# Will this change to a Trainium2 kernel pass its check?

The kernel runs 3 model parts in a row (ditl, santa, persimmon) on the 8 cores of one Trainium2 chip. It is written with Tile and Bass and kept as a source tree under src/, which a build step joins into one file. The check builds it, runs it in the instruction-level simulator with the race detector on, and compares the outputs with a reference. The source before the change passes.

## The change

~~~diff
--- a/src/persimmon/keys.py
+++ b/src/persimmon/keys.py
@@ -1,23 +1,17 @@
-from src.common.groups import Groups
-from src.common.section import section
 from src.common.types import BF16
-def turn(env, m, ns, which, banks):
-    nc, a, c = env.nc, env.arena, env.consts
-    with section(env, "c_keys", which) as s:
-        groups = Groups(env, s, banks)
-        for n in ns:
-            kr = env.stream.get(f"c_k{n // 4}")
-            pair = kr[:, 2 * (n % 4) : 2 * (n % 4) + 2, :]
-            def matmuls(bank):
-                for i in range(8):
-                    last = nc.tensor.transpose(bank.bitcast(BF16)[:, i * 128 : (i + 1) * 128], pair[:, i // 4, (i % 4) * 128 : (i % 4 + 1) * 128], c.ident[:])
-                return last
-            eng, up, copy = ((nc.vector, s.dve, nc.vector.tensor_copy), (nc.scalar, s.act, nc.scalar.copy))[n % 2 and n < 11]
-            groups.run(matmuls, (eng, up, lambda bank: [copy(pair.rearrange("p g f -> p (g f)"), bank.bitcast(BF16))]))
-            if n % 4 == 3 or n == ns[-1]:
-                for up in (s.pe, s.dve, s.act):
-                    s.free(up, kr)
-        s.free(s.pe, c.ident)
-        s.free(s.dve, *a.banks(*banks))
-        s.free(s.act, *a.banks(*banks))
+def units(env, s, groups, ns):
+    nc, c = env.nc, env.consts
+    for n in ns:
+        kr = env.stream.get(f"c_k{n // 4}")
+        pair = kr[:, 2 * (n % 4) : 2 * (n % 4) + 2, :]
+        def matmuls(bank):
+            for i in range(8):
+                last = nc.tensor.transpose(bank.bitcast(BF16)[:, i * 128 : (i + 1) * 128], pair[:, i // 4, (i % 4) * 128 : (i % 4 + 1) * 128], c.ident[:])
+            return last
+        eng, up, copy = ((nc.vector, s.dve, nc.vector.tensor_copy), (nc.scalar, s.act, nc.scalar.copy))[n % 2 and n < 11]
+        bank = env.arena.psum[groups.banks[groups.at % len(groups.banks)]]
+        groups.run(matmuls, (eng, up, lambda bank: [copy(pair.rearrange("p g f -> p (g f)"), bank.bitcast(BF16))]))
+        s.free(up, kr, bank)
+        s.free(s.pe, kr)
+    s.free(s.pe, c.ident)
 
--- a/src/persimmon/layer.py
+++ b/src/persimmon/layer.py
@@ -1,4 +1,6 @@
 from src.common import consts, exchange
+from src.common.groups import Groups
+from src.common.section import section
 from src.persimmon import keys, ln, out, plan, prepare, proj, scores, softmax, values, weights
 from src.persimmon import rotate as turns
 def load(env):
@@ -10,7 +12,14 @@
     prepare.coefficients(env, env.persimmon)
     consts.ready_pool(env)
 def turn_keys(env, ns, which, banks=(6, 7, 4, 5)):
-    keys.turn(env, env.persimmon, ns, which, banks)
+    with section(env, "c_keys", which) as s:
+        keys.units(env, s, Groups(env, s, banks), ns)
+def turn_last_keys(env, ns, banks):
+    units, groups = iter(ns), []
+    def step(s, n):
+        groups or groups.append(Groups(env, s, banks))
+        keys.units(env, s, groups[0], [next(units) for _ in range(n)])
+    return step
 def load_projection(env, i):
     weights.projection(env, i)
 def load_values(env, js):
--- a/src/santa/attention.py
+++ b/src/santa/attention.py
@@ -94,7 +94,7 @@
         env.nc.tensor.wait_ge(a.s.act.sem, a.weighed[N - 1])
         products.run(a.s, 12)
     half(env, m, 1, 0, {1: values, N + 3: project})
-def other(env, m, second):
+def other(env, m, second, keys):
     def queries(a):
         for h in range(2):
             a.queries = qkv.queries(env, m, a.s, 0, h, 4 + h)
@@ -106,9 +106,7 @@
     def turn(a):
         a.nc.tensor.wait_ge(a.s.dve.sem, a.s.dve.n)
         second.turn(a.s, env.gains)
-    def keep_warm(a):
-        for _ in range(2):
-            warm.one(env, 3)
-        a.s.free(a.s.pe, env.consts.ones, env.consts.blocks)
-    half(env, m, 0, 1, {-1: queries, 1: keep_warm, 2: keep_warm, 3: keep_warm, 4: lambda a: out.add(env, m, a.s, 1, 0, env.ditl.y, 1), 5: norm, 7: lambda a: second.level(a.s), N + 3: turn})
+    half(env, m, 0, 1, {
+        -1: queries, 1: lambda a: keys(a.s, 2), 2: lambda a: keys(a.s, 2), 3: lambda a: out.add(env, m, a.s, 1, 0, env.ditl.y, 1),
+        4: norm, 6: lambda a: second.level(a.s), 8: turn})
 
--- a/src/santa/layer.py
+++ b/src/santa/layer.py
@@ -44,10 +44,11 @@
             give(cc, 3, m, 1, i)
         env.stream.behind(*(getattr(m, f"po1{n}") for n in range(4)))
         weights.up(env, range(4))
+        weights.down(env, (0, 1))
     at = {name: env.pack_b.at[name][0] for name in env.pack_b.at}
     env.b_up, env.gains = at["b_up"], (at["g_m"], at["b_m"])
     gains, one, two = env.gains, ln.Second(env, m, 1, c.power3), ln.Second(env, m, 0, c.power4)
-    attention.other(env, m, one)
+    attention.other(env, m, one, persimmon.turn_last_keys(env, range(4), (1, 3)))
     landing = [getattr(m, f"zo0{n}")[:] for n in range(4)] + [m.h2s1a[:], m.h2s1b[:], m.h2s0[:], env.y0_all[:, :, :]]
     with tc.collective(replica_groups=ALL, shared_outs=landing, sems=6) as cc:
         exchange.gather(cc, 2, m.h2s1a[:], m.h21a[:], "R p k i -> S p R k i")
@@ -55,12 +56,11 @@
         exchange.gather(cc, 5, m.h2s1b[:], m.h21b[:], "R p k i -> S p R k i")
         out.products(env, out.Products(env, m, 0, (4, 5, 6, 7)), 12, 0)
         persimmon.coefficients(env)
-        persimmon.turn_keys(env, range(4), 1, (0, 1))
         out.add_bias(env, m, 1, 2, hold_pool=True)
         for i in range(4):
             give(cc, 0, m, 0, i)
         env.stream.behind(*(getattr(m, f"po0{n}") for n in range(4)))
-        weights.down(env, range(4))
+        weights.down(env, (2, 3))
         warm.up(env, 2, 7, 0)
         ffn.up_first(env, m, env.b_up)
         env.stream.pause()
--- a/src/santa/plan.py
+++ b/src/santa/plan.py
@@ -24,10 +24,10 @@
     "v": ([128, 6, 128], BF16, A + 34 * KB),
     "p": ([128, 3, 768], BF16, A + 18 * KB),
     "pt": ([128, 2, 768], BF16, A + 24 * KB),
-    "mixq": ([128, 2, 128], BF16, A + 52 * KB),
-    "nm": ([128, 12], F32, A + 52 * KB + 512),
-    "sums": ([128, 12], F32, A + 52 * KB + 576),
-    "rec": ([128, 12], F32, A + 52 * KB + 640),
+    "mixq": ([128, 2, 128], BF16, A + 67 * KB),
+    "nm": ([128, 12], F32, A + 67 * KB + 512),
+    "sums": ([128, 12], F32, A + 67 * KB + 576),
+    "rec": ([128, 12], F32, A + 67 * KB + 640),
     "mix0": ([128, 2, 384], BF16, A + 3 * KB + 512),
     "mix1": ([128, 2, 384], BF16, A + 2 * KB),
     "pairs32": ([128, 128], F32, A + 27 * KB),
~~~

## Review

The diff moves the transposes of key units 0 to 3 into attention.other and indexes groups.banks and groups.at by hand. What do banks, at and run mean in that class, and when does a bank get reused?

~~~text
$ cat -n src/common/groups.py | sed -n '1,40p'
1	class Groups:
2	    def __init__(self, env, s, banks):
3	        self.env, self.s, self.banks, self.at = env, s, banks, 0
4	        self.freed = {b: None for b in banks}
5	    def run(self, matmuls, *outs):
6	        b = self.banks[self.at % len(self.banks)]
7	        self.at += 1
8	        for count, n in self.freed[b] or ():
9	            self.env.nc.tensor.wait_ge(count.sem, n)
10	        bank = self.env.arena.bank(b)
11	        n = self.s.pe.up(matmuls(bank))
12	        self.freed[b] = []
13	        for engine, count, f in outs:
14	            engine.wait_ge(self.s.pe.sem, n)
15	            for inst in f(bank):
16	                count.up(inst)
17	            self.freed[b].append((count, count.n))
18	        return bank
~~~

Groups.run takes banks[at % len], waits for the earlier readers of that bank within the same group only, and calls env.arena.bank(b) (src/common/groups.py lines 6 to 10). The changed keys.py reads env.arena.psum before run. Around attention.py's hunks, which steps hold which banks, and what does half do at each number?

~~~text
$ cat -n src/santa/attention.py | sed -n '1,80p'
1	from src.common import warm
2	from src.common.section import section
3	from src.common.types import ACT, AX, BF16, MAX
4	from src.santa import out, qkv
5	ITEMS = [(t, h) for t in (5, 4, 3, 2, 1, 0) for h in (0, 1)]
6	N = 6
7	class Attention:
8	    def __init__(self, env, m, s, g):
9	        self.env, self.m, self.s, self.nc, self.c, self.first = env, m, s, env.nc, env.consts, N * (1 - g)
10	        zero = [0] * (N + 5)
11	        self.maxed, self.weighed, self.turned, self.out, self.mixed, self.normed, self.back, self.last = (list(zero) for _ in range(8))
12	        self.values = self.queries = 0
13	    def item(self, i):
14	        return ITEMS[self.first + i]
15	    def column(self, t, i):
16	        return t[:, self.first + i : self.first + i + 1]
17	    def scores(self, i):
18	        nc, m, s, c, (t, h) = self.nc, self.m, self.s, self.c, self.item(i)
19	        pair, n = self.env.arena.bank(2 * (i % 2), 2), (t + 1) * 128
20	        q = m.q[:, h, t * 128 : (t + 1) * 128]
21	        nc.tensor.wait_ge(s.act.sem, max(self.weighed[i - 2], self.queries))
22	        for lo in range(0, n, 512):
23	            hi, bank = min(lo + 512, n), pair[:, lo // 512, :]
24	            last = nc.tensor.matmul(bank[:, : hi - lo], q, m.kt[:, lo:hi], start=True, stop=hi < n)
25	        last = nc.tensor.matmul(bank[:, n - 128 - lo : n - lo], c.ident[:], c.causal_t[:], start=False, stop=True)
26	        nc.vector.wait_ge(s.pe.sem, s.pe.up(last))
27	        flat = pair.rearrange("p b f -> p (b f)")[:, :n]
28	        self.maxed[i] = s.dve.up(nc.vector.tensor_reduce(out=self.column(m.nm, i), in_=flat, axis=AX, op=MAX, negate=True))
29	        nc.scalar.wait_ge(s.dve.sem, self.maxed[i])
30	        nc.scalar.wait_ge(s.pe.sem, self.turned[i - 3])
31	        self.weighed[i] = s.act.up(nc.scalar.activation(m.p[:, i % 3, :n], flat, ACT.Exp, bias=self.column(m.nm, i), accum_out=self.column(m.sums, i)))
32	    def turn(self, i):
33	        nc, m, s, c, n = self.nc, self.m, self.s, self.c, (self.item(i)[0] + 1) * 128
34	        bank = self.env.arena.bank(4 + i % 2).bitcast(BF16)
35	        nc.tensor.wait_ge(s.act.sem, self.weighed[i])
36	        nc.tensor.wait_ge(s.dve.sem, self.out[i - 2])
37	        for j in range(0, n, 128):
38	            last = nc.tensor.transpose(bank[:, j : j + 128], m.p[:, i % 3, j : j + 128], c.ident[:])
39	        self.turned[i] = s.pe.up(last)
40	        nc.vector.wait_ge(s.act.sem, self.weighed[i])
41	        s.dve.up(nc.vector.reciprocal(self.column(m.rec, i), self.column(m.sums, i)))
42	        nc.vector.wait_ge(s.pe.sem, self.turned[i])
43	        self.out[i] = s.dve.up(nc.vector.tensor_copy(m.pt[:, i % 2, :n], bank[:, :n]))
44	    def mix(self, i):
45	        nc, m, s, t = self.nc, self.m, self.s, self.item(i)[0]
46	        bank = self.env.arena.bank(6 + i % 2)[:, 0:128]
47	        nc.tensor.wait_ge(s.dve.sem, max(self.out[i], self.last[i - 2], self.values))
48	        for j in range(t + 1):
49	            last = nc.tensor.matmul(bank, m.pt[:, i % 2, j * 128 : (j + 1) * 128], m.v[:, j, :], start=j == 0, stop=j == t)
50	        self.mixed[i] = s.pe.up(last)
51	        nc.scalar.wait_ge(s.pe.sem, self.mixed[i])
52	        nc.scalar.wait_ge(s.dve.sem, self.out[i])
53	        self.normed[i] = s.act.up(nc.scalar.activation(m.mixq[:, i % 2, :], bank, ACT.Copy, scale=self.column(m.rec, i)))
54	    def finish(self, i):
55	        nc, m, s, c, (t, h) = self.nc, self.m, self.s, self.c, self.item(i)
56	        bank = self.env.arena.bank(6 + i % 2).bitcast(BF16)[:, 512:640]
57	        nc.tensor.wait_ge(s.act.sem, self.normed[i])
58	        self.back[i] = s.pe.up(nc.tensor.transpose(bank, m.mixq[:, i % 2, :], c.ident[:]))
59	        nc.vector.wait_ge(s.pe.sem, self.back[i])
60	        mix, full = (m.mix0, m.mix1)[t // 3], self.env.arena.bank(6 + i % 2).bitcast(BF16)
61	        first = 8 * (t % 3)
62	        for j in range(3):
63	            us = [u for u in range(first, first + 8) if u % 3 == j]
64	            at, n = 512 + 16 * (us[0] - first), len(us)
65	            src = full[:, at : at + 48 * n].rearrange("p (u i) -> p u i", i=48)[:, :, 0:16]
66	            dst = mix[:, h, 128 * j + 16 * (us[0] // 3) :][:, 0 : 16 * n].rearrange("p (u i) -> p u i", i=16)
67	            self.last[i] = s.dve.up(nc.vector.tensor_copy(dst, src))
68	        if i == N - 1:
69	            s.free(s.dve, mix)
70	def half(env, m, g, which, between):
71	    c = env.consts
72	    with section(env, f"b_attention{g}", which) as s:
73	        a = Attention(env, m, s, g)
74	        between.get(-1, lambda a: None)(a)
75	        for i in range(N + 4):
76	            for step, at in ((a.scores, i), (a.turn, i - 2), (a.mix, i - 3), (a.finish, i - 4)):
77	                if 0 <= at < N:
78	                    step(at)
79	            between.get(i, lambda a: None)(a)
80	        banks = env.arena.banks
~~~

What do arena.bank, banks and psum do in the arena file, and is a psum entry replaced when bank is called?

~~~text
$ cat -n src/common/arena.py | sed -n '1,60p'
1	from src.common.types import F32, KB, P
2	SLAB = 207 * KB
3	BANK = 512
4	class Arena:
5	    def __init__(self, nc, stack):
6	        self.nc = nc
7	        self.base = -(-nc.sbuf_base // 32) * 32
8	        self.slab = stack.enter_context(nc.sbuf_tensor("slab", [P, SLAB // 4], F32))
9	        assert nc.sbuf_base == self.base + SLAB
10	        pairs = [nc.alloc_psum_tensor(f"pair{i}", [P, 2, BANK], F32) for i in range(2)]
11	        self.psum = [pairs[0], pairs[0], pairs[1], pairs[1], *(nc.alloc_psum_tensor(f"bank{i}", [P, 1, BANK], F32) for i in range(4, 8))]
12	    def place(self, name, shape, dtype, at):
13	        size = 4 if dtype == F32 else 2
14	        for d in shape[1:]:
15	            size *= d
16	        assert at % 32 == 0 and at + size <= SLAB, (name, at, size)
17	        return self.nc.alloc_sbuf_tensor_at(name, list(shape), dtype, offset=self.base + at)
18	    def table(self, layer, rows):
19	        out = Table()
20	        for name, (shape, dtype, at) in rows.items():
21	            setattr(out, name, self.place(f"{layer}_{name}", shape, dtype, at))
22	        return out
23	    def bank(self, i, n=1):
24	        return self.psum[i][:, :, :] if n == 2 else self.psum[i][:, i % 2 if i < 4 else 0, :]
25	    def banks(self, *which):
26	        return list({id(self.psum[i]): self.psum[i] for i in which}.values())
27	class Table:
28	    pass
~~~

Arena line 11 makes banks 0 and 1 one tile and banks 2 and 3 another, so the keys' banks 1 and 3 share tiles with the score pairs of attention.py line 19, while half's item widths at g=0 decide which halves are used. Which engines free which tiles at the end of half, and what do the callbacks in other do at each step?

~~~text
$ cat -n src/santa/attention.py | sed -n '70,114p'
70	def half(env, m, g, which, between):
71	    c = env.consts
72	    with section(env, f"b_attention{g}", which) as s:
73	        a = Attention(env, m, s, g)
74	        between.get(-1, lambda a: None)(a)
75	        for i in range(N + 4):
76	            for step, at in ((a.scores, i), (a.turn, i - 2), (a.mix, i - 3), (a.finish, i - 4)):
77	                if 0 <= at < N:
78	                    step(at)
79	            between.get(i, lambda a: None)(a)
80	        banks = env.arena.banks
81	        s.free(s.pe, m.q, m.kt, m.v, m.p, m.pt, m.mixq, c.ident, c.causal_t)
82	        s.free(s.dve, *banks(4, 5, 6, 7), at=a.last[N - 1])
83	        s.free(s.act, *banks(6, 7), at=a.normed[N - 1])
84	        s.free(s.dve, m.v, m.sums, m.rec, m.pt, *banks(0, 2))
85	        s.free(s.act, m.q, m.p, m.nm, m.sums, m.rec, m.mixq, *banks(0, 2))
86	def later(env, m, products):
87	    def values(a):
88	        a.values = qkv.values(env, m, a.s, 6)
89	        for _ in range(4):
90	            warm.one(env, 7)
91	        a.s.free(a.s.pe, env.consts.ones, env.consts.blocks)
92	    def project(a):
93	        env.nc.tensor.wait_ge(a.s.dve.sem, a.last[N - 1])
94	        env.nc.tensor.wait_ge(a.s.act.sem, a.weighed[N - 1])
95	        products.run(a.s, 12)
96	    half(env, m, 1, 0, {1: values, N + 3: project})
97	def other(env, m, second):
98	    def queries(a):
99	        for h in range(2):
100	            a.queries = qkv.queries(env, m, a.s, 0, h, 4 + h)
101	        a.s.free(a.s.pe, m.xs0, m.wf)
102	        a.s.free(a.s.act, m.bias)
103	    def norm(a):
104	        out.add(env, m, a.s, 1, 1, env.ditl.y, 3)
105	        second.spread(a.s)
106	    def turn(a):
107	        a.nc.tensor.wait_ge(a.s.dve.sem, a.s.dve.n)
108	        second.turn(a.s, env.gains)
109	    def keep_warm(a):
110	        for _ in range(2):
111	            warm.one(env, 3)
112	        a.s.free(a.s.pe, env.consts.ones, env.consts.blocks)
113	    half(env, m, 0, 1, {-1: queries, 1: keep_warm, 2: keep_warm, 3: keep_warm, 4: lambda a: out.add(env, m, a.s, 1, 0, env.ditl.y, 1), 5: norm, 7: lambda a: second.level(a.s), N + 3: turn})
~~~

The diff moves out.add from callback 4 to callback 3, and persimmon keys now share the section with it. What banks, semaphores and tiles do out.add and its neighbours in src/santa/out.py use, and what do they wait on?

~~~text
$ cat -n src/santa/out.py | sed -n '1,75p'
1	from src.common import bias
2	from src.common.section import section
3	from src.common.types import ADD
4	ORDER = (0, 2, 1, 3)
5	def load(env, m):
6	    halves = [env.ins[name][h : h + 1024] for name in ("santa_b_o", "santa_b_down") for h in (0, 1024)]
7	    bias.load(env.nc.sync, m.brow, halves)
8	def build(env, m):
9	    nc, c = env.nc, env.consts
10	    nc.vector.memset(m.zeros[:], 0.0)
11	    for lo in (0, 64):
12	        rows = slice(lo, lo + 64)
13	        wide = lambda t: t[rows, rows].unsqueeze(1).broadcast_to([64, 2, 64])
14	        nc.vector.tensor_scalar_mul(m.pairs32[rows].rearrange("p (b f) -> p b f", b=2), wide(c.ident32), 0.5)
15	        nc.vector.tensor_copy(m.pairs16[rows].rearrange("p (b f) -> p b f", b=2), wide(c.ident))
16	class Products:
17	    def __init__(self, env, m, g, banks):
18	        self.env, self.m, self.g, self.banks, self.at, self.busy = env, m, g, banks, 0, {}
19	    def run(self, s, n, dve=True):
20	        nc, m, g, w, mix = self.env.nc, self.m, self.g, self.env.stream.get("b_o"), (self.m.mix0, self.m.mix1)[self.g]
21	        for _ in range(n):
22	            nb, j, b = ORDER[self.at // 3], self.at % 3, self.banks[self.at % len(self.banks)]
23	            count, value, before = self.busy.get(b, (None, 0, None))
24	            if before is s:
25	                nc.tensor.wait_ge(count.sem, value)
26	            bank, part = self.env.arena.bank(b), getattr(m, f"po{g}{nb}")
27	            for h in range(2):
28	                last = nc.tensor.matmul(bank, mix[:, h, 128 * j : 128 * j + 128], w[:, h, 512 * nb : 512 * nb + 512], start=h == 0, stop=h == 1)
29	            eng, count, copy = ((nc.scalar, s.act, nc.scalar.copy), (nc.vector, s.dve, nc.vector.tensor_copy))[self.at % 2 and dve]
30	            eng.wait_ge(s.pe.sem, s.pe.up(last))
31	            self.busy[b] = (count, count.up(copy(part[:, j, :], bank)), s)
32	            s.free(count, part)
33	            self.at += 1
34	        s.free(s.pe, mix, w)
35	    def free_own(self, s):
36	        for b in self.banks:
37	            count, value, section = self.busy.get(b, (None, 0, None))
38	            if section is s:
39	                s.free(count, self.env.arena.psum[b], at=value)
40	def products(env, p, n, which):
41	    with section(env, "b_out", which) as s:
42	        p.run(s, n)
43	        p.free_own(s)
44	def add(env, m, s, g, pair, x, b):
45	    nc, c = env.nc, env.consts
46	    ps, own, cols = env.arena.bank(b), slice(64 * g, 64 * g + 64), slice(512 * pair, 512 * pair + 512)
47	    nc.tensor.matmul(ps, m.pairs16[own], x[own, cols], start=True, stop=False, skip_group_check=True)
48	    halves = [(h, slice(64 * h, 64 * h + 48)) for h in range(2)]
49	    for h, rows in halves:
50	        nc.tensor.matmul(ps[rows], c.ones[32 * h : 32 * h + 1, 0:48], m.brow[32 * h : 32 * h + 1, cols], start=False, stop=False, skip_group_check=True)
51	    zs = [getattr(m, f"zo{g}{pair + 2 * h}") for h in range(2)]
52	    for t in range(3):
53	        for h, rows in halves:
54	            last = nc.tensor.matmul(ps[rows], c.fold[:, t, :], zs[h][:, t, :], start=False, stop=t == 2, skip_group_check=True)
55	    nc.vector.wait_ge(s.pe.sem, s.pe.up(last))
56	    n = s.dve.up(nc.vector.bn_stats(out=work(m, g)[:, 6 * pair : 6 * pair + 6], in_=ps))
57	    nc.scalar.wait_ge(s.dve.sem, n)
58	    x1 = (m.x10, m.x11)[g]
59	    s.act.up(nc.scalar.copy(x1[:, cols], ps))
60	    s.free(s.pe, m.pairs16, x, m.brow, c.ones, c.fold, *zs)
61	    s.free(s.dve, m.work)
62	    s.free(s.act, x1, *env.arena.banks(b))
63	def work(m, g):
64	    return m.work[:, 32 * g : 32 * g + 32]
65	def sums(env, m, g, pair, x, which, b):
66	    with section(env, "b_x1", which) as s:
67	        add(env, m, s, g, pair, x, b)
68	def add_bias(env, m, g, first, hold_pool=False):
69	    nc, a, c, x1 = env.nc, env.arena, env.consts, (m.x10, m.x11)[g]
70	    with section(env, "b_bd", 0) as s:
71	        for pair in range(2):
72	            b, cols = first + pair, slice(512 * pair, 512 * pair + 512)
73	            for h in range(2):
74	                p = slice(64 + 32 * h, 65 + 32 * h)
75	                last = nc.tensor.matmul(a.bank(b)[64 * h : 64 * h + 64], c.ones[p, 0:64], m.brow[p, cols], start=True, stop=True)
~~~

out.add (src/santa/out.py lines 44 to 62) has no PE wait before its line 47 write to bank 1, and keys unit 2 is read there by DVE; attention.py's mix(0) waits only for out[0]. Open hazards: bank 1 and 3 ordering, mixq's bytes at A + 67 KB, the c_k0 stream and down weights order, repeated frees. Does section, imported at line 2, add hidden waits, and what do frees do?

~~~text
$ cat -n src/common/section.py | sed -n '1,70p'
1	from contextlib import contextmanager
2	ENGINES = ("pe", "act", "dve", "pool", "sp")
3	class Count:
4	    def __init__(self, sem):
5	        self.sem, self.n = sem, 0
6	    def up(self, inst, by=1):
7	        inst.then_inc(self.sem, by)
8	        self.n += by
9	        return self.n
10	class Section:
11	    def __init__(self, sems, done):
12	        self.done = done
13	        for name, sem in zip(ENGINES, sems):
14	            setattr(self, name, Count(sem))
15	    def free(self, count, *tensors, at=None):
16	        self.done.setdefault((count.sem, count.n if at is None else at), []).extend(t[:] for t in tensors)
17	@contextmanager
18	def section(env, name, which=0):
19	    done = {}
20	    s = Section(env.sems[which], done)
21	    with env.tc.tile_critical(name=name, done=done):
22	        yield s
23	        for e in ENGINES:
24	            c = getattr(s, e)
25	            if c.n:
26	                done.setdefault((c.sem, c.n), [])
~~~

The diff moves mixq, nm, sums and rec from A + 52 KB to A + 67 KB. Which tiles of the santa plan lie across A + 67 KB to A + 67 KB + 688, and which tiles lay at A + 52 KB?

~~~text
$ cat -n src/santa/plan.py | sed -n '1,75p'
1	from src.common.types import BF16, F32, KB
2	A = 4 * KB
3	T = A + 196 * KB
4	SLOTS = [A + (100 + 8 * i) * KB for i in range(12)]
5	TABLE = {
6	    "wf": ([128, 8, 512], BF16, A + 44 * KB),
7	    "ga": ([128, 2, 2, 8], BF16, A + 58 * KB + 512),
8	    "ga32": ([128, 2, 2, 8], F32, A + 58 * KB + 576),
9	    "fold": ([128, 2, 256], F32, A + 59 * KB),
10	    "rows": ([44, 128], BF16, A + 43 * KB),
11	    "cols": ([128, 44], F32, T + 6688),
12	    "bias": ([128, 4], F32, T + 6880),
13	    "work": ([128, 64], F32, A + 8 * KB),
14	    "brow": ([128, 1024], BF16, A),
15	    "xn": ([128, 1024], BF16, A + 6 * KB),
16	    **{f"xt{g}": ([128, 8, 48], BF16, A + 40 * KB + 768 * g) for g in range(2)},
17	    "xs0": ([128, 8, 8, 48], BF16, A + 12 * KB),
18	    "xs1": ([128, 8, 8, 48], BF16, A + 18 * KB),
19	    "kv": ([128, 2, 96], BF16, A + 42 * KB),
20	    "kvs": ([128, 8, 2, 96], BF16, A + 64 * KB),
21	    "q": ([128, 2, 768], BF16, A + 28 * KB),
22	    "kt": ([128, 768], BF16, A + 31 * KB),
23	    "vt": ([128, 768], BF16, A + 32 * KB + 512),
24	    "v": ([128, 6, 128], BF16, A + 34 * KB),
25	    "p": ([128, 3, 768], BF16, A + 18 * KB),
26	    "pt": ([128, 2, 768], BF16, A + 24 * KB),
27	    "mixq": ([128, 2, 128], BF16, A + 52 * KB),
28	    "nm": ([128, 12], F32, A + 52 * KB + 512),
29	    "sums": ([128, 12], F32, A + 52 * KB + 576),
30	    "rec": ([128, 12], F32, A + 52 * KB + 640),
31	    "mix0": ([128, 2, 384], BF16, A + 3 * KB + 512),
32	    "mix1": ([128, 2, 384], BF16, A + 2 * KB),
33	    "pairs32": ([128, 128], F32, A + 27 * KB),
34	    "pairs16": ([128, 128], BF16, A + 27 * KB + 512),
35	    "zeros": ([1, 128], BF16, A + 27 * KB + 768),
36	    **{f"po1{i}": ([128, 3, 512], BF16, SLOTS[5 + i // 2] + i % 2 * 3 * KB) for i in range(4)},
37	    **{f"po0{i}": ([128, 3, 512], BF16, A + (18, 21, 28, 31)[i] * KB) for i in range(4)},
38	    **{f"zo{g}{i}": ([128, 3, 512], BF16, SLOTS[8 + 2 * g + i // 2] + i % 2 * 3 * KB) for g in range(2) for i in range(4)},
39	    "x11": ([128, 1024], F32, A + 12 * KB),
40	    "x10": ([128, 1024], F32, A + 16 * KB),
41	    "xn21": ([128, 1024], BF16, A + 36 * KB),
42	    "xn20": ([128, 1024], BF16, A + 2 * KB),
43	    "h21a": ([128, 10, 48], BF16, A + 24 * KB),
44	    "h21b": ([128, 6, 48], BF16, A + 24 * KB + 960),
45	    "h20": ([128, 16, 48], BF16, A + 25 * KB + 512),
46	    "h2s1a": ([128, 8, 10, 48], BF16, A + 40 * KB),
47	    "h2s1b": ([128, 8, 6, 48], BF16, A + 47 * KB + 512),
48	    "h2s0": ([128, 8, 16, 48], BF16, A + 52 * KB),
49	    **{f"hid{g}{i}": ([128, 2, 384], BF16, A + (28 + 6 * g) * KB + 1536 * i) for g in range(2) for i in range(4)},
50	    **{f"part1{i}": ([128, 3, 512], BF16, (A + 20 * KB, SLOTS[11], SLOTS[11] + 3 * KB)[i]) for i in range(3)},
51	    **{f"part0{i}": ([128, 3, 512], BF16, A + (52 + 3 * i) * KB) for i in range(4)},
52	    **{f"z{i}": ([128, 3, 512], BF16, A + (64 + 3 * i) * KB) for i in range(4)},
53	    "ya": ([128, 512], BF16, A + 5 * KB),
54	    "yb": ([128, 512], BF16, A + 6 * KB),
55	    **{f"yo{i}": ([128, 512], BF16, SLOTS[3] + i * KB) for i in range(4)},
56	}
~~~

The diff puts weights.down for (0, 1) earlier and reads c_k0 through env.stream.get in keys.units inside the attention section. Where is class Stream set across src/, and where are its get, load, behind and pause called?

~~~text
$ grep -rnE 'c_k|b_down|b_up|stream\.(behind|pause|start|get|load|put)|class Stream|KB\b.*67' src
src/ditl/layer.py:19:    for name in ("b_mod", "b_up"):
src/ditl/layer.py:21:    bias.load(nc.sync, m.brow, [env.ins[name][:] for name in ("ditl_b_o", "ditl_b_down")])
src/ditl/layer.py:41:        pack.out(nc, m.bmod[:], "b_mod", "b_up")
src/ditl/layer.py:47:        env.stream.behind(m.xt)
src/ditl/layer.py:65:    env.stream.behind(m.mix0, m.mix1)
src/ditl/plan.py:14:    "bmod": ([128, 80], F32, A + 8 * KB + 672),
src/ditl/mod.py:20:    nc, c, n, w = env.nc, env.consts, TILES[part], env.stream.get(f"a_mod{part}")
src/ditl/weights.py:4:    env.stream.load(f"a_mod{part}", [128, cols.stop - cols.start], lambda t: [(t[:], env.ins["ditl_w_mod"][:, cols])], slot=(0, 6)[part])
src/ditl/weights.py:7:        env.stream.load(f"a_{name}{j}", [128, 4, 1024], lambda t, j=j: [(t[:], tiled(env.ins[f"ditl_w_{name}"], 4 * j, 4))], slot=slots[j])
src/ditl/weights.py:9:    env.stream.load("a_qkv", [128, 3, 8, 128], lambda t: [(t[:, i], env.ins[f"ditl_w_{n}"].rearrange("(p k) c -> p k c", k=8)) for i, n in enumerate("qkv")], slot=2)
src/ditl/weights.py:15:        env.stream.load(f"a_up{j}", [128, 8, 512], lambda t, part=part: [(t[:], tiled(env.ins["ditl_w_up"], 0, 8, part))], slot=(10, 11, 0, 1, 2, 3, 4, 5)[j])
src/ditl/ffn.py:13:            ps, w, hid = a.bank(4 + j % 4), env.stream.get(f"a_up{j}"), hidden(m)[j // 2]
src/ditl/ffn.py:37:            w = env.stream.get(f"a_down{k // 4}")
src/ditl/ffn.py:46:                s.free(s.pe, env.stream.get(f"a_down{k // 4}"))
src/ditl/ffn.py:53:        s.free(s.pe, *hidden(m), m.brow, c.ones, *(env.stream.get(f"a_down{j}") for j in (6, 7)))
src/ditl/qkv.py:15:    nc, a, c, w = env.nc, env.arena, env.consts, env.stream.get("a_qkv")
src/ditl/out.py:16:    ws = [env.stream.get(f"a_o{j}") for j in range(2)]
src/main.py:13:        "santa_w_up": (None, EIGHT), "santa_b_up": (EIGHT,), "santa_w_down": (EIGHT, None),
src/common/stream.py:6:class Stream:
src/santa/layer.py:37:        env.stream.behind(m.xt0, m.kv)
src/santa/layer.py:45:        env.stream.behind(*(getattr(m, f"po1{n}") for n in range(4)))
src/santa/layer.py:48:    env.b_up, env.gains = at["b_up"], (at["g_m"], at["b_m"])
src/santa/layer.py:62:        env.stream.behind(*(getattr(m, f"po0{n}") for n in range(4)))
src/santa/layer.py:65:        ffn.up_first(env, m, env.b_up)
src/santa/layer.py:66:        env.stream.pause()
src/santa/layer.py:72:        ffn.up(env, m, 1, 2, env.b_up, two.level)
src/santa/layer.py:73:        env.stream.pause()
src/santa/layer.py:77:        ffn.up(env, m, 1, 3, env.b_up)
src/santa/layer.py:78:        env.stream.pause()
src/santa/layer.py:102:        ffn.up(env, m, 0, 0, env.b_up)
src/santa/layer.py:103:        stream.pause()
src/santa/layer.py:109:        ffn.up(env, m, 0, 1, env.b_up)
src/santa/layer.py:110:        stream.pause()
src/santa/layer.py:114:        ffn.up(env, m, 0, 2, env.b_up, persimmon.level(env))
src/santa/layer.py:115:        stream.pause()
src/santa/layer.py:119:        ffn.up(env, m, 0, 3, env.b_up)
src/santa/layer.py:120:        stream.pause()
src/santa/layer.py:121:        stream.behind(c.h, c.hp)
src/santa/fold.py:10:    for name in ("b_q", "b_k", "b_v", "b_up", "g_m", "b_m"):
src/santa/fold.py:14:    nc, wkv, wq = env.nc, env.stream.get("b_kv"), env.stream.get("b_q")
(64 lines in all)
~~~

Section.free files tensors in done under (semaphore, count) pairs, and section opens a tile_critical with that done. The plan puts kvs (8*2*96*2 = 3072 bytes) at 64 to 67 KB, so mixq at 67 KB begins where it ends, and z1 lies at 67 KB; the grep named layer.py lines. What order do collectives, loads and sections take in santa/layer.py around the attention?

~~~text
$ cat -n src/santa/layer.py | sed -n '20,82p'
20	    zs = [getattr(m, f"zo{g}{n}")[:] for n in out.ORDER[i - 1 : i + 1]] if i % 2 else None
21	    exchange.scatter(cc, slot + i // 2, getattr(m, f"zo{g}{nb}")[:], getattr(m, f"po{g}{nb}")[:], "R (S i) t f -> S (R i) t f", i=16, wait=i % 2 == 1, acquire=zs)
22	def attention_half(env):
23	    tc, m, x, c = env.tc, env.santa, env.ditl.y, env.consts
24	    landing = [m.xs0[:], m.xs1[:], m.kvs[:]] + [getattr(m, f"zo1{n}")[:] for n in range(4)]
25	    with tc.collective(replica_groups=ALL, shared_outs=landing, sems=5) as cc:
26	        warm.up(env, 2, 7)
27	        ln.first(env, m, x)
28	        exchange.gather(cc, 0, m.xs1[:], m.xt1[:], "R p k i -> S p R k i")
29	        env.pack_b.out(env.nc, m.cols[:], "b_q", "b_m")
30	        fold.bias_out(env, m)
31	        qkv.keys_values(env, m)
32	        exchange.settle(env, m.xt1)
33	        exchange.gather(cc, 1, m.kvs[:], m.kv[:], "R p k t -> S p R k t")
34	        exchange.gather(cc, 2, m.xs0[:], m.xt0[:], "R p k i -> S p R k i")
35	        out.load(env, m)
36	        persimmon.load(env)
37	        env.stream.behind(m.xt0, m.kv)
38	        persimmon_weights.keys(env, (0,))
39	        persimmon.turn_keys(env, range(4, 12), 0)
40	        warm.up(env, 2, 3, 1)
41	        qkv.later(env, m)
42	        attention.later(env, m, out.Products(env, m, 1, (0, 1, 2, 3)))
43	        for i in range(4):
44	            give(cc, 3, m, 1, i)
45	        env.stream.behind(*(getattr(m, f"po1{n}") for n in range(4)))
46	        weights.up(env, range(4))
47	    at = {name: env.pack_b.at[name][0] for name in env.pack_b.at}
48	    env.b_up, env.gains = at["b_up"], (at["g_m"], at["b_m"])
49	    gains, one, two = env.gains, ln.Second(env, m, 1, c.power3), ln.Second(env, m, 0, c.power4)
50	    attention.other(env, m, one)
51	    landing = [getattr(m, f"zo0{n}")[:] for n in range(4)] + [m.h2s1a[:], m.h2s1b[:], m.h2s0[:], env.y0_all[:, :, :]]
52	    with tc.collective(replica_groups=ALL, shared_outs=landing, sems=6) as cc:
53	        exchange.gather(cc, 2, m.h2s1a[:], m.h21a[:], "R p k i -> S p R k i")
54	        exchange.settle(env, m.h21a)
55	        exchange.gather(cc, 5, m.h2s1b[:], m.h21b[:], "R p k i -> S p R k i")
56	        out.products(env, out.Products(env, m, 0, (4, 5, 6, 7)), 12, 0)
57	        persimmon.coefficients(env)
58	        persimmon.turn_keys(env, range(4), 1, (0, 1))
59	        out.add_bias(env, m, 1, 2, hold_pool=True)
60	        for i in range(4):
61	            give(cc, 0, m, 0, i)
62	        env.stream.behind(*(getattr(m, f"po0{n}") for n in range(4)))
63	        weights.down(env, range(4))
64	        warm.up(env, 2, 7, 0)
65	        ffn.up_first(env, m, env.b_up)
66	        env.stream.pause()
67	        out.sums(env, m, 0, 0, x, 0, 6)
68	        ditl.finish(env, cc, 4)
69	        with section(env, "b_ln2b", 1) as s:
70	            out.add(env, m, s, 0, 1, x, 7)
71	            two.spread(s)
72	        ffn.up(env, m, 1, 2, env.b_up, two.level)
73	        env.stream.pause()
74	        with section(env, "b_ln2c", 1) as s:
75	            two.turn(s, gains)
76	        exchange.gather(cc, 3, m.h2s0[:], m.h20[:], "R p k i -> S p R k i")
77	        ffn.up(env, m, 1, 3, env.b_up)
78	        env.stream.pause()
79	        out.add_bias(env, m, 0, 4)
80	def down(env, cc, slot, g, nb, i, between=None, then=None):
81	    m = env.santa
82	    part = ffn.down(env, m, g, nb, i, between)
~~~

The grep for stream uses found class Stream at src/common/stream.py line 6 and many get calls, but its 40 lines did not show the c_k loads. How do load, get, behind and pause order the weight loads, and which of them could block if weights.down (0, 1) goes in earlier?

~~~text
$ cat -n src/common/stream.py | sed -n '1,60p'
1	from src.common.types import BF16, KB
2	SLOT = 8 * KB
3	SLOTS = 12
4	RING = 104 * KB
5	CACHE = 80 * KB
6	class Stream:
7	    def __init__(self, env):
8	        self.env, self.loads = env, {}
9	        self.sems = [env.tc.alloc_semaphore(f"slot{i}") for i in range(SLOTS + 3)]
10	        self.gate, self.held = env.tc.alloc_semaphore("gate"), 0
11	        self.paused = env.tc.alloc_semaphore("paused")
12	    def behind(self, *sources):
13	        sp = self.env.nc.sync
14	        with self.env.tc.tile_critical(name="behind", done={(self.paused, 1): [t[:] for t in sources]}):
15	            sp.clobber_nop([sp.lower_ap(t[:]) for t in sources])
16	            sp.nop().then_inc(self.paused, 1)
17	    def sent(self, source):
18	        self.held += 1
19	        self.behind(source)
20	    def pause(self):
21	        self.held += 1
22	        with self.env.tc.tile_critical(name="pause", done={(self.paused, 1): []}):
23	            self.env.nc.sync.wait_ge(self.gate, self.held)
24	            self.env.nc.sync.nop().then_inc(self.paused, 1)
25	    def close(self):
26	        self.behind(*{t.name: t for t in self.loads.values()}.values())
27	    def go(self, engine):
28	        engine.nop().then_inc(self.gate, 1)
29	    def load(self, name, shape, srcs, slot):
30	        at = RING + slot * SLOT if slot < SLOTS else CACHE + (slot - SLOTS) * SLOT
31	        t = self.env.arena.place(f"w_{name}", shape, BF16, at)
32	        parts, done, sem = srcs(t), {}, self.sems[slot]
33	        with self.env.tc.tile_critical(name=f"load_{name}", done=done):
34	            for view, src in parts:
35	                self.env.nc.sync.dma_start(out=view, in_=src).then_inc(sem, 16)
36	            done[(sem, 16 * len(parts))] = [t[:]]
37	        self.loads[name] = t
38	        return t
39	    def get(self, name):
40	        return self.loads[name]
~~~

The hazards of c_k0 and the moved down loads need their slots, which the earlier grep cut off. Which slot does each stream.load in src/santa and src/persimmon take, and where are the persimmon key loads called?

~~~text
$ grep -rnE '"c_k|c_k\{|b_down|b_o"|slot=\(|slot=[0-9a-z]|slots = |weights\.(keys|down|up|load)|load_keys|turn_keys|^SLOTS|env\.keys' src
src/ditl/layer.py:21:    bias.load(nc.sync, m.brow, [env.ins[name][:] for name in ("ditl_b_o", "ditl_b_down")])
src/ditl/layer.py:50:        weights.up(env, range(0, 6))
src/ditl/layer.py:66:    weights.up(env, (6, 7))
src/ditl/layer.py:67:    weights.down(env, (0, 1))
src/ditl/layer.py:71:    weights.down(env, range(2, 8))
src/ditl/weights.py:4:    env.stream.load(f"a_mod{part}", [128, cols.stop - cols.start], lambda t: [(t[:], env.ins["ditl_w_mod"][:, cols])], slot=(0, 6)[part])
src/ditl/weights.py:7:        env.stream.load(f"a_{name}{j}", [128, 4, 1024], lambda t, j=j: [(t[:], tiled(env.ins[f"ditl_w_{name}"], 4 * j, 4))], slot=slots[j])
src/ditl/weights.py:9:    env.stream.load("a_qkv", [128, 3, 8, 128], lambda t: [(t[:, i], env.ins[f"ditl_w_{n}"].rearrange("(p k) c -> p k c", k=8)) for i, n in enumerate("qkv")], slot=2)
src/ditl/weights.py:15:        env.stream.load(f"a_up{j}", [128, 8, 512], lambda t, part=part: [(t[:], tiled(env.ins["ditl_w_up"], 0, 8, part))], slot=(10, 11, 0, 1, 2, 3, 4, 5)[j])
src/common/stream.py:3:SLOTS = 12
src/santa/layer.py:17:    persimmon_weights.keys(env, (1, 2))
src/santa/layer.py:38:        persimmon_weights.keys(env, (0,))
src/santa/layer.py:39:        persimmon.turn_keys(env, range(4, 12), 0)
src/santa/layer.py:46:        weights.up(env, range(4))
src/santa/layer.py:58:        persimmon.turn_keys(env, range(4), 1, (0, 1))
src/santa/layer.py:63:        weights.down(env, range(4))
src/santa/plan.py:4:SLOTS = [A + (100 + 8 * i) * KB for i in range(12)]
src/santa/weights.py:4:    load("b_kv", [128, 2, 2, 8, 128], lambda t: [(t[:, i], ins[n].rearrange("(h p k) c -> p h k c", **shape)) for i, n in enumerate(("santa_w_k", "santa_w_v"))], slot=8)
src/santa/weights.py:5:    load("b_q", [128, 2, 8, 256], lambda t: [(t[:], ins["santa_w_q"].rearrange("(h p k) c -> p h k c", **shape))], slot=9)
src/santa/weights.py:7:    env.stream.load("b_o", [128, 2, 2048], lambda t: [(t[:], tiled(env.ins["santa_w_o"], 0, 2))], slot=7)
src/santa/weights.py:11:        env.stream.load(f"b_up{j}", [128, 8, 512], lambda t, j=j, cols=cols: [(t[:], tiled(env.ins["santa_w_up"], 8 * (j % 2), 8, cols))], slot=j)
src/santa/weights.py:14:        env.stream.load(f"b_down{j}", [128, 2, 2048], lambda t, j=j: [(t[:], tiled(env.ins["santa_w_down"], 2 * j, 2))], slot=4 + j)
src/santa/ffn.py:54:    ws = [env.stream.get(f"b_down{j}") for j in range(4)]
src/santa/ffn.py:55:    with section(env, f"b_down{g}{nb}", i % 2) as s:
src/santa/out.py:6:    halves = [env.ins[name][h : h + 1024] for name in ("santa_b_o", "santa_b_down") for h in (0, 1024)]
src/santa/out.py:20:        nc, m, g, w, mix = self.env.nc, self.m, self.g, self.env.stream.get("b_o"), (self.m.mix0, self.m.mix1)[self.g]
src/persimmon/layer.py:12:def turn_keys(env, ns, which, banks=(6, 7, 4, 5)):
src/persimmon/weights.py:4:        env.stream.load(f"c_k{j}", [128, 8, 512], lambda t, j=j: [(t[:], w[:, 8 * j : 8 * j + 8, :])], slot=12 + j)
src/persimmon/weights.py:8:        env.stream.load(f"c_v{j}", [128, 8, 512], lambda t, j=j: [(t[:], w[:, 8 * j : 8 * j + 8, :])], slot=(8, 0, 1)[j])
src/persimmon/weights.py:11:    env.stream.load(f"c_w{n}", [128, 16, 256], lambda t: [(t[:], env.ins[f"persimmon_w_{n}"].rearrange("(p k) c -> p k c", k=16))], slot=9 + i)
src/persimmon/weights.py:13:    env.stream.load("c_o", [128, 16, 256], lambda t: [(t[:], env.ins["persimmon_w_o"].rearrange("(k p) c -> p k c", p=128))], slot=2)
src/persimmon/scores.py:4:    kr, bank = env.stream.get(f"c_k{j}"), a.bank(j)
src/persimmon/prepare.py:8:    nc.sync.dma_start(out=m.bo[:], in_=broadcast(ins["persimmon_b_o"], 256, 48))
src/persimmon/keys.py:6:    with section(env, "c_keys", which) as s:
src/persimmon/keys.py:9:            kr = env.stream.get(f"c_k{n // 4}")
~~~

In the santa plan mixq at 67 KB meets z1 at 67 KB, and other plans may place tiles there too. Which tiles of the ditl and santa plans are written with an offset between 60 and 79 KB, so that they may hold bytes of A + 67 KB to A + 67 KB + 688 during the attention?

~~~text
$ grep -rnE '(\b(5[0-9]|6[0-9]|7[0-9])\b.*KB)|y0_all|^(A|T|X|B|C) = ' src
src/ditl/layer.py:75:    exchange.to_core_0(env, cc, (slot, [env.y0_all[r] for r in range(8)], m.y[:], env.y0_all[:, :, :]))
src/ditl/layer.py:80:        env.nc.sync.dma_start(out=rows.rearrange("i r f -> r i f")[:, :, cols], in_=env.y0_all[:, p : p + n, cols])
src/ditl/plan.py:2:A = 4 * KB
src/ditl/plan.py:7:    "work": ([128, 64], F32, A + 8 * KB),
src/ditl/plan.py:20:    "xs0": ([128, 8, 8, 64], BF16, A + 12 * KB),
src/ditl/plan.py:21:    "xs1": ([128, 8, 8, 64], BF16, A + 20 * KB),
src/ditl/plan.py:24:    "xt": ([128, 2, 8, 64], BF16, A + 34 * KB),
src/ditl/plan.py:30:    "brow": ([128, 1024], BF16, A + 76 * KB),
src/ditl/plan.py:31:    "q": ([128, 2, 2, 8, 64], BF16, A + 44 * KB),
src/ditl/plan.py:32:    "k": ([128, 2, 2, 8, 64], BF16, A + 48 * KB),
src/ditl/plan.py:33:    "v": ([128, 8, 2, 65], BF16, A + 52 * KB),
src/ditl/plan.py:34:    "mw": ([128, 4, 128], BF16, A + 54 * KB + 256),
src/ditl/plan.py:35:    "mixq": ([128, 8, 128], BF16, A + 55 * KB + 256),
src/ditl/plan.py:36:    "rec": ([128, 4, 4], F32, A + 57 * KB + 256),
src/ditl/plan.py:37:    "mx": ([128, 2, 4], F32, A + 57 * KB + 320),
src/ditl/plan.py:38:    "mix0": ([128, 512], BF16, A + 58 * KB),
src/ditl/plan.py:39:    "mix1": ([128, 512], BF16, A + 59 * KB),
src/ditl/plan.py:40:    "mixes": ([128, 8, 2, 64], BF16, A + 60 * KB),
src/ditl/plan.py:41:    "h2": ([128, 8, 128], BF16, A + 62 * KB),
src/ditl/plan.py:42:    "gate0": ([128, 1024], F32, A + 68 * KB),
src/ditl/plan.py:43:    "gate1": ([128, 1024], F32, A + 72 * KB),
src/common/env.py:10:        self.y0_all = self.nc.dram_tensor("y0_all", [8, 128, 1024], BF16)
src/santa/layer.py:51:    landing = [getattr(m, f"zo0{n}")[:] for n in range(4)] + [m.h2s1a[:], m.h2s1b[:], m.h2s0[:], env.y0_all[:, :, :]]
src/santa/plan.py:2:A = 4 * KB
src/santa/plan.py:3:T = A + 196 * KB
src/santa/plan.py:7:    "ga": ([128, 2, 2, 8], BF16, A + 58 * KB + 512),
src/santa/plan.py:8:    "ga32": ([128, 2, 2, 8], F32, A + 58 * KB + 576),
src/santa/plan.py:9:    "fold": ([128, 2, 256], F32, A + 59 * KB),
src/santa/plan.py:13:    "work": ([128, 64], F32, A + 8 * KB),
src/santa/plan.py:20:    "kvs": ([128, 8, 2, 96], BF16, A + 64 * KB),
src/santa/plan.py:27:    "mixq": ([128, 2, 128], BF16, A + 52 * KB),
src/santa/plan.py:28:    "nm": ([128, 12], F32, A + 52 * KB + 512),
src/santa/plan.py:29:    "sums": ([128, 12], F32, A + 52 * KB + 576),
src/santa/plan.py:30:    "rec": ([128, 12], F32, A + 52 * KB + 640),
src/santa/plan.py:48:    "h2s0": ([128, 8, 16, 48], BF16, A + 52 * KB),
src/santa/plan.py:51:    **{f"part0{i}": ([128, 3, 512], BF16, A + (52 + 3 * i) * KB) for i in range(4)},
src/santa/plan.py:52:    **{f"z{i}": ([128, 3, 512], BF16, A + (64 + 3 * i) * KB) for i in range(4)},
src/persimmon/plan.py:2:A = 4 * KB
src/persimmon/plan.py:3:T = A + 196 * KB
src/persimmon/plan.py:11:    "qd": ([48, 4, 2, 64], BF16, A + 3 * KB),
(47 lines in all)
~~~

The last grep put ditl gate0 at A + 68 KB, past mixq's group end at A + 67 KB + 688, but left persimmon/plan.py mostly unseen. The greps also showed b_down slots 4 + j and c_k0 in slot 12. Bank 1 stays unordered; second.turn's banks and the library's rules were not read. Does the check report that race?

## Verdict

1. The change runs key units 0 to 3 on banks 1 and 3 after attention steps 1 and 2, and out.add on bank 1 after step 3 and bank 3 after step 4. Formerly turn_keys had a separate section.
2. Scores: other takes ITEMS 6 to 11, t at most 2, so n is at most 384; banks 0 and 2 suffice. Closed.
3. Bank 3: the ACT copy of unit 3 precedes normed[0] (step 3); finish(0) makes PE wait for it in step 4 before add. Closed.
4. Bank 1, the weightiest: unit 2 is copied out by DVE after out[0] of step 2. In step 3 PE waits for weighed[1] (attention.py 21, 35), out[-1], which is 0 (36), and out[0] (47), all issued before that copy. Groups.run's waits on earlier readers protect only later units of the same group, and out.add line 47 writes bank 1 with no wait. At step 4 mix(1) would have waited for out[1], behind the copy. PE's write and DVE's read are unordered: fires.
5. Memory: kvs ends at A + 67 KB, where mixq now begins; ditl gate0 starts at 68 KB; z1 shares the bytes. Persimmon's plan was unread: open.
6. Loads: b_down0 and 1 take slots 4 and 5; po10 and po11 lie in slot 5, behind the po1 gate (layer.py 45). Slot 4 held a_up6 earlier (src/ditl/weights.py line 15); its release was not traced: open, likely harmless.
7. second.turn at step 8 and its banks were unread: open.

Forecast: data race.

## The check

~~~text
tile_stack_ditl_santa_persimmon.py: 50 modules, 2068 lines
E   concourse.bass_interp.WorkerRaceCondition: Worker process crashed during simulation: 1 (exit code 1), 2 (exit code 1), 3 (exit code 1), 4 (exit code 1), 5 (exit code 1), 6 (exit code 1), 7 (exit code 1), 8 (exit code 1)
E   Worker 1 raised bass_rust.PsumBankConflict: PSUM bank conflict (core 0): PE WRITE(pair0) and the earlier DVE READ(pair0) both use PSUM bank 1, partitions 0-31, and nothing orders them: the earlier instruction is DVE instruction #208 and engine PE is only synchronized with DVE instructions through #207. Two engines may not access one 2048-byte PSUM bank within the same 32-partition quadrant at the same time, reads included and whether or not their bytes overlap (here partitions 0-127 on DVE and 0-127 on PE): the bank is one single-ported RAM per partition and the hardware does not arbitrate. On trn2 the NEFF runs to completion and NRT reports TRAINIUM_NC_ERROR_TYPE_PSUM_COLLISION (NRT_EXEC_COMPLETED_WITH_ERR, code 1004), a colliding read can return corrupted data and a colliding Activation or DVE write is mostly dropped; measured for every pairing of a PE write, an Activation read or write and a DVE read or write in one block, clean across quadrants and across banks. Order the two with a semaphore wait, or put them on different banks. (neuron-cc's scheduler fences such pairs, in a
E   Prior Instruction I-2770 : DVE TensorCopy wait:S[pe1]>=90 out=[dt.bfloat16@timed_kernel/w_c_k0_2203_set+2048:[[4096, 128], [1, 1024]]] in=[dt.bfloat16@pair0_set+1024:[[2048, 128], [1, 1024]]]  update:S[dve1]++1 layer=timed_kernel
E   Current Instruction I-2806 :  PE Matmult out=[dt.float32@pair0_set+512:[[1024, 128], [1, 512]]] in=[dt.bfloat16@timed_kernel/a_y_114_set+65536:[[1024, 64], [1, 512]], dt.bfloat16@timed_kernel/b_pairs16_1365_set+8192:[[128, 64], [1, 128]]] start_tensor_calc=True stop_tensor_calc=False tile_size=(64, 128) tile_position=(64, 0)  layer=timed_kernel
E   Prior READ AP: PhysicalAccessPattern(ap=[[2048, 128], [1, 1024]], offset=1024, dtype=dt.bfloat16, dynamic_ap_info=None, memref='pair0', memsetref='pair0_set', shape_register=None, bass_ap=None)
E   Current WRITE AP: PhysicalAccessPattern(ap=[[1024, 128], [1, 512]], offset=512, dtype=dt.float32, dynamic_ap_info=None, memref='pair0', memsetref='pair0_set', shape_register=None, bass_ap=None)
E   Prior Instruction Traceback:
E     File "test_sim_stack_ditl_santa_persimmon.py", line 1161, in test_tile_stack_ditl_santa_persimmon
E       _rtest()
E     File "test_sim_stack_ditl_santa_persimmon.py", line 867, in test_tile_stack_ditl_santa_persimmon
E       _ret = tile_stack_ditl_santa_persimmon_kernel(tc, ins, outs)
E     File "src/main.py:24, in tile_stack_ditl_santa_persimmon_kernel
E       schedule__run(env)
E     File "src/schedule.py:8, in schedule__run
E       santa_layer__attention_half(env)
E     File "src/santa/layer.py:51, in santa_layer__attention_half
E       santa_attention__other(env, m, one, persimmon_layer__turn_last_keys(env, range(4), (1, 3)))
E     File "src/santa/attention.py:109, in santa_attention__other
E       santa_attention__half(env, m, 0, 1, {
E     File "src/santa/attention.py:79, in santa_attention__half
E       between.get(i, lambda a: None)(a)
E     File "src/santa/attention.py:110, in <lambda>
E       -1: queries, 1: lambda a: keys(a.s, 2), 2: lambda a: keys(a.s, 2), 3: lambda a: santa_out__add(env, m, a.s, 1, 0, env.ditl.y, 1),
E     File "src/persimmon/layer.py:21, in step
E       persimmon_keys__units(env, s, groups[0], [next(units) for _ in range(n)])
E     File "src/persimmon/keys.py:13, in persimmon_keys__units
E       groups.run(matmuls, (eng, up, lambda bank: [copy(pair.rearrange("p g f -> p (g f)"), bank.bitcast(common_types__BF16))]))
E     File "src/common/groups.py:15, in run
E       for inst in f(bank):
E     File "src/persimmon/keys.py:13, in <lambda>
E       groups.run(matmuls, (eng, up, lambda bank: [copy(pair.rearrange("p g f -> p (g f)"), bank.bitcast(common_types__BF16))]))
E   Current Instruction Traceback:
E     File "test_sim_stack_ditl_santa_persimmon.py", line 1161, in test_tile_stack_ditl_santa_persimmon
E       _rtest()
E     File "test_sim_stack_ditl_santa_persimmon.py", line 867, in test_tile_stack_ditl_santa_persimmon
E       _ret = tile_stack_ditl_santa_persimmon_kernel(tc, ins, outs)
E     File "src/main.py:24, in tile_stack_ditl_santa_persimmon_kernel
E       schedule__run(env)
E     File "src/schedule.py:8, in schedule__run
E       santa_layer__attention_half(env)
...
E       -1: queries, 1: lambda a: keys(a.s, 2), 2: lambda a: keys(a.s, 2), 3: lambda a: santa_out__add(env, m, a.s, 1, 0, env.ditl.y, 1),
E     File "src/santa/out.py:47, in santa_out__add
E       nc.tensor.matmul(ps, m.pairs16[own], x[own, cols], start=True, stop=False, skip_group_check=True)
E   (The other workers' errors are in this exception's `raised`, and on stderr.)
1 failed
~~~

## Finding the cause

The check answered that the race is real: DVE instruction 208, the copy of unit 2, against the PE matmul of out.py line 47 on bank 1. The same change runs second.turn at step 8 instead of N + 3. Which banks and waits do spread, level and turn of Second use?

~~~text
$ grep -rnE 'class |def |bank|wait_ge|free|\.up\(' src/santa/ln.py
6:def halves(ap):
8:def first(env, m, x):
12:        banks = norm.places(env, 0, 8)
13:        one, two = norm.turn(nc, s, banks, [m.xn[:, k:1024:8] for k in range(8)], c.ident[:], [ready] * 2)
15:            eng.wait_ge(s.pe.sem, n)
16:            src = halves(a.bank(i).bitcast(BF16)[:, 0 : (hi - lo) * 128].rearrange("p (k t) -> p k t", k=hi - lo))
19:                up.up(copy(xt[:, lo:hi, :], src[:, g]))
20:                s.free(up, xt)
22:        s.free(s.dve, x, m.xn, m.work, c.power2, *a.banks(0))
23:        s.free(s.act, *a.banks(0))
24:        s.free(s.pe, c.ident, m.xn, c.ones, c.blocks, *a.banks(7))
25:        s.free(s.pool, c.power2, c.minus_half)
26:class Second:
27:    def __init__(self, env, m, g, power):
29:    def spread(self, s):
31:        s.free(s.dve, self.m.work)
32:    def level(self, s, idle=lambda: None):
35:        norm.level(self.nc, s, xn[:], norm.chunks(x1), self.w, 2, cfg.EPS, c.minus_half, self.power, m.pairs32, self.env.arena.bank(0), idle)
36:        s.free(s.pe, m.pairs32)
37:        s.free(s.dve, x1, xn, m.work, self.power, *self.env.arena.banks(0))
38:        s.free(s.pool, self.power, c.minus_half)
39:    def turn(self, s, cols):
43:            tiles = [a.bank(b).bitcast(BF16)[:, 128 * i : 128 * i + 128] for i in range(len(ks))]
46:            n = s.pe.up(last)
47:            (nc.vector, nc.scalar)[b // 2].wait_ge(s.pe.sem, n)
54:                        s.dve.up(nc.vector.tensor_scalar(out=out, in0=src[:, 64 * h : 64 * h + 48], scalar1=gain, scalar2=shift, op0=MUL, op1=ADD))
56:                        s.act.up(nc.scalar.activation(out, src[:, 64 * h : 64 * h + 48], ACT.Identity, bias=shift, scale=gain))
57:        s.free(s.pe, xn, c.ident)
58:        s.free(s.dve, first, m.cols, *a.banks(0))
59:        s.free(s.act, second, m.cols, *a.banks(2))
~~~

For the patch, DVE's own order after unit 2 matters: attention.py line 28 makes maxed[3] on DVE in step 3, after that copy. Which lines of src/ use the maxed and out lists, so that a PE wait on a.maxed[3] rests on a stored value?

~~~text
$ grep -rnE 'maxed|self\.out\b|a\.out\b|3: lambda a' src/santa
src/santa/attention.py:11:        self.maxed, self.weighed, self.turned, self.out, self.mixed, self.normed, self.back, self.last = (list(zero) for _ in range(8))
src/santa/attention.py:28:        self.maxed[i] = s.dve.up(nc.vector.tensor_reduce(out=self.column(m.nm, i), in_=flat, axis=AX, op=MAX, negate=True))
src/santa/attention.py:29:        nc.scalar.wait_ge(s.dve.sem, self.maxed[i])
src/santa/attention.py:36:        nc.tensor.wait_ge(s.dve.sem, self.out[i - 2])
src/santa/attention.py:43:        self.out[i] = s.dve.up(nc.vector.tensor_copy(m.pt[:, i % 2, :n], bank[:, :n]))
src/santa/attention.py:47:        nc.tensor.wait_ge(s.dve.sem, max(self.out[i], self.last[i - 2], self.values))
src/santa/attention.py:52:        nc.scalar.wait_ge(s.dve.sem, self.out[i])
src/santa/attention.py:110:        -1: queries, 1: lambda a: keys(a.s, 2), 2: lambda a: keys(a.s, 2), 3: lambda a: out.add(env, m, a.s, 1, 0, env.ditl.y, 1),
~~~

The greps showed that out is stored and that maxed is read at attention.py line 29 by ACT; Second.level takes bank 0 and turn loops banks by b, freeing 0 and 2. Which waits and which of banks 0 to 3 do turn's PE writes in ln.py lines 26 to 60 take?

~~~text
$ cat -n src/santa/ln.py | sed -n '26,60p'
26	class Second:
27	    def __init__(self, env, m, g, power):
28	        self.env, self.m, self.g, self.nc, self.w, self.power = env, m, g, env.nc, out.work(m, g), power
29	    def spread(self, s):
30	        norm.aggregate(self.nc, s, self.w, 2)
31	        s.free(s.dve, self.m.work)
32	    def level(self, s, idle=lambda: None):
33	        m, c, g = self.m, self.env.consts, self.g
34	        x1, xn = ((m.x10, m.xn20), (m.x11, m.xn21))[g]
35	        norm.level(self.nc, s, xn[:], norm.chunks(x1), self.w, 2, cfg.EPS, c.minus_half, self.power, m.pairs32, self.env.arena.bank(0), idle)
36	        s.free(s.pe, m.pairs32)
37	        s.free(s.dve, x1, xn, m.work, self.power, *self.env.arena.banks(0))
38	        s.free(s.pool, self.power, c.minus_half)
39	    def turn(self, s, cols):
40	        nc, m, c, a, g = self.nc, self.m, self.env.consts, self.env.arena, self.g
41	        xn, (first, second) = (m.xn21, (m.h21a, m.h21b)) if g else (m.xn20, (m.h20, m.h20))
42	        for b, ks in ((0, range(0, 5)), (2, range(5, 8))):
43	            tiles = [a.bank(b).bitcast(BF16)[:, 128 * i : 128 * i + 128] for i in range(len(ks))]
44	            for dst, k in zip(tiles, ks):
45	                last = nc.tensor.transpose(dst, xn[:, 128 * k : 128 * k + 128], c.ident[:])
46	            n = s.pe.up(last)
47	            (nc.vector, nc.scalar)[b // 2].wait_ge(s.pe.sem, n)
48	            for src, k in zip(tiles, ks):
49	                for h in range(2):
50	                    tile = k + 8 * h
51	                    out = (m.h21b[:, k - 5 + 3 * h, :] if b else m.h21a[:, k + 5 * h, :]) if g else m.h20[:, tile, :]
52	                    gain, shift = (m.cols[:, i + tile : i + tile + 1] for i in cols)
53	                    if b == 0:
54	                        s.dve.up(nc.vector.tensor_scalar(out=out, in0=src[:, 64 * h : 64 * h + 48], scalar1=gain, scalar2=shift, op0=MUL, op1=ADD))
55	                    else:
56	                        s.act.up(nc.scalar.activation(out, src[:, 64 * h : 64 * h + 48], ACT.Identity, bias=shift, scale=gain))
57	        s.free(s.pe, xn, c.ident)
58	        s.free(s.dve, first, m.cols, *a.banks(0))
59	        s.free(s.act, second, m.cols, *a.banks(2))
~~~

The patch would have PE wait for DVE's maxed[3] before the bank 1 write. Does norm.level, called at ln.py line 35, make DVE wait for ACT?

~~~text
$ grep -rnE 'def |wait_ge|up\(' src/common/norm.py
2:def stats(nc, s, x, work, i):
3:    return s.dve.up(nc.vector.bn_stats(out=work[:, 6 * i : 6 * i + 6], in_=x))
4:def normalise(nc, s, out, x, work, groups, eps, minus_half, power, rows=slice(0, 128), idle=lambda count, n: None):
6:    nc.vector.wait_ge(s.dve.sem, s.dve.n)
8:    n = s.dve.up(nc.vector.bn_aggr(out=w[:, at : at + 2], in_=w[:, :at]))
9:    nc.vector.wait_ge(s.dve.sem, n)
10:    n = s.dve.up(nc.vector.tensor_scalar(out=v, in0=w[:, at + 1 : at + 2], scalar1=eps, scalar2=None, op0=ADD))
12:    nc.gpsimd.wait_ge(s.dve.sem, n)
13:    n = s.pool.up(nc.gpsimd.tensor_tensor(out=r, in0=v, in1=minus_half[rows], op=POW))
15:    nc.vector.wait_ge(s.pool.sem, n)
16:    return [s.dve.up(nc.vector.tensor_scalar(out=out[:, i * 512 : (i + 1) * 512], in0=part, scalar1=w[:, at : at + 1], scalar2=r, op0=SUB, op1=MUL))
18:def aggregate(nc, s, w, groups):
20:    nc.vector.wait_ge(s.dve.sem, s.dve.n)
21:    s.dve.up(nc.vector.bn_aggr(out=w[:, at : at + 2], in_=w[:, :at]))
22:def level(nc, s, out, x, w, groups, eps, minus_half, power, pairs, bank, idle=lambda: None):
26:    nc.tensor.wait_ge(s.dve.sem, s.dve.n)
27:    n = s.pe.up(nc.tensor.matmul(bank[:, 0:2], pairs[:], w[:, at : at + 2], start=True, stop=True))
28:    nc.vector.wait_ge(s.pe.sem, n)
29:    step = lambda inst: nc.vector.wait_ge(s.dve.sem, s.dve.up(inst))
34:    n = s.dve.up(nc.vector.tensor_scalar(out=v, in0=whole, scalar1=eps, scalar2=None, op0=ADD))
35:    nc.gpsimd.wait_ge(s.dve.sem, n)
36:    n = s.pool.up(nc.gpsimd.tensor_tensor(out=r, in0=v, in1=minus_half[:], op=POW))
38:    nc.vector.wait_ge(s.pool.sem, n)
39:    nc.vector.wait_ge(s.act.sem, acts)
41:        s.dve.up(nc.vector.tensor_scalar(out=out[:, i * 512 : (i + 1) * 512], in0=part, scalar1=mean, scalar2=r, op0=SUB, op1=MUL))
43:def chunks(x):
45:def places(env, first, n):
47:def turn(nc, s, banks, cols, ident, ready):
50:            nc.tensor.wait_ge(s.dve.sem, ready[k // 4])
53:            yield s.pe.up(last)
~~~

The listing of ln.py showed that turn writes banks 0 and 2, and the grep of norm.py that norm.level makes PE wait for dve.n before its bank 0 write and DVE wait for acts, whose value was not printed, so ACT's reads of banks 1 and 3 are not shown as covered; turn does not write those banks. Does a PE wait on maxed[3] before out.add clear the bank 1 conflict?

The message names PE's WRITE of bank 1 in pair0, from src/santa/out.py line 47, against DVE's READ by instruction 208, the copy at src/persimmon/keys.py line 13. PE was synchronized with DVE only through 207. With banks (1, 3), unit 2 is copied out of bank 1 by DVE after step 2, behind out[0]. In step 3 scores(3) and turn(1) make PE wait for weighed[1] and mix(0) for out[0]; all of these were issued before the copy. Groups.run remembers the copy in freed[1], but out.add does not use that record. The change set it off with the callbacks on attention.py line 110: keys at 2 directly followed by add at 3. DVE's maxed[3] in step 3 comes behind the copy, so a wait for it orders the two.

~~~diff
--- a/src/santa/attention.py
+++ b/src/santa/attention.py
@@ -100,6 +100,9 @@
             a.queries = qkv.queries(env, m, a.s, 0, h, 4 + h)
         a.s.free(a.s.pe, m.xs0, m.wf)
         a.s.free(a.s.act, m.bias)
+    def add(a):
+        a.nc.tensor.wait_ge(a.s.dve.sem, a.maxed[3])
+        out.add(env, m, a.s, 1, 0, env.ditl.y, 1)
     def norm(a):
         out.add(env, m, a.s, 1, 1, env.ditl.y, 3)
         second.spread(a.s)
@@ -107,6 +110,6 @@
         a.nc.tensor.wait_ge(a.s.dve.sem, a.s.dve.n)
         second.turn(a.s, env.gains)
     half(env, m, 0, 1, {
-        -1: queries, 1: lambda a: keys(a.s, 2), 2: lambda a: keys(a.s, 2), 3: lambda a: out.add(env, m, a.s, 1, 0, env.ditl.y, 1),
+        -1: queries, 1: lambda a: keys(a.s, 2), 2: lambda a: keys(a.s, 2), 3: add,
         4: norm, 6: lambda a: second.level(a.s), 8: turn})
 
~~~

The check likely passes. PE waits for maxed[3], which DVE makes after unit 2's copy. Bank 3 is ordered by finish(0) waiting for normed[0]. The least certain part is memory at A + 67 KB in plans not fully read.

~~~text
tile_stack_ditl_santa_persimmon.py: 50 modules, 2071 lines
Relative error of output 0 in the simulator: 2.409e-03
Relative error of output 1 in the simulator: 4.862e-03
Relative error of output 2 in the simulator: 5.117e-03
1 passed
~~~

The fix was run again with one part left out at a time (lines of the changed kernel):
- src/santa/attention.py:103: needed; without it: E   NameError: name 'add' is not defined
- src/santa/attention.py:110: needed; without it: E   concourse.bass_interp.WorkerRaceCondition: Worker process crashed during simulation: 1 (exit code 1), 2 (exit code 1), 3 (exit code 1), 4 (exit code 1), 5 (exit code 1), 6 (exit code 1), 7 (exit c

## Why

In the changed kernel, DVE copies unit 2 of the keys out of PSUM bank 1 (tile pair0) at src/persimmon/keys.py line 13, in the callback of step 2. In the callback of step 3, out.add writes that bank from PE at src/santa/out.py line 47. PE's last DVE wait before that write, in mix(0), is for out[0], which precedes the copy; Groups.run records the copy in freed[1], which out.add does not consult. The check named this pair: DVE instruction 208, with PE synchronized through 207. With a PE wait for maxed[3], which DVE makes after the copy, the check passed; without the edit of line 110, WorkerRaceCondition came back. In these runs, out.add's bank 1 write failed where an earlier DVE read of that bank in the section lay beyond PE's last DVE wait, and held where no such read did.

Read before the verdict: src/common/groups.py:1-40, src/santa/attention.py:1-80, src/common/arena.py:1-60, src/santa/attention.py:70-114, src/santa/out.py:1-75, src/common/section.py:1-70, src/santa/plan.py:1-75, src/santa/layer.py:20-82, src/common/stream.py:1-60.
